# Will this change to a Trainium2 kernel pass its check?

The kernel runs 3 model parts in a row (lintf, moonenc, read2) on the 8 cores of one Trainium2 chip. It is written with Tile and Bass and kept as a source tree under src/, which a build step joins into one file. The check builds it, runs it in the instruction-level simulator with the race detector on, and compares the outputs with a reference. The source before the change passes.

## The change

~~~diff
--- a/src/lintf/program.py
+++ b/src/lintf/program.py
@@ -1,6 +1,7 @@
 from src.common import banks, exchange, warm
 from src.common.names import AF
-from src.lintf import merge, mix, mlp, norm1, project
+from src.lintf import late, merge, mix, mlp, norm1, project
+from src.lintf.config import LATE_WINDOWS
 from src.moonenc import program as moonenc
 from src.moonenc.project import tables
 from src.read2 import fill
@@ -95,7 +96,8 @@
     K.act.preload_act_table(AF.Exp)
     mlp.bias(K)
     mlp.total(K, 0)
-    fill.window(K, WINDOWS["part"])
+    K.pe.wait_ge(K.lm.pa, 2)
+    late.window(K, LATE_WINDOWS[0])
     for p in (1, 2, 3):
         mlp.total(K, p)
 
--- a/src/moonenc/program.py
+++ b/src/moonenc/program.py
@@ -20,7 +20,6 @@
     K.pool.sem_inc(T.vec, 1)
     for e in (K.pe, K.act, K.dve):
         e.wait_ge(T.vec, 6)
-    fill.wait_all(K, K.pe, WINDOWS["part"].stop)
     for l in range(2):
         if l == 0:
             x, moved = lintf_mlp.result(K)
@@ -29,8 +28,7 @@
             normed.centered(K, mlp.result(K), T.dvA, T.poA, C.DV_A)
         project.scaled(K, l)
         if l == 0:
-            late.window(K, LC.LATE_WINDOWS[0])
-            spin(4, 2)
+            spin(4, 5)
         else:
             fill.turns(K, WINDOWS["norm1"])
             spin(2, 1)
--- a/src/order.py
+++ b/src/order.py
@@ -6,10 +6,10 @@
 OWN = ("l.xo", "m.cos", "m.sin")
 REST = (
     ("lm", "land_mix", 16), ("lm", "out_mix", 16), "r.tab0",
-    ("lm", "land_h3", 16), ("lm", "out_h", 64), "r.tab1", "m.wq0", "m.wk0", "m.wv0",
-    ("lm", "land_p3", 16), ("lm", "out_p", 64), "m.wo0", "m.up00", "m.up01", "m.b_up0",
-    ("mm", "land_qkv0", 16), ("mm", "out_qkv0", 32), "m.dn00", "m.dn01", "m.wq1", "m.wk1", "m.wv1",
-    ("mm", "land_mix0", 16), ("mm", "out_mix0", 16), "r.tab2", "r.tab3",
+    ("lm", "land_h3", 16), ("lm", "out_h", 64), "m.wq0", "m.wk0", "m.wv0", "m.up00", "m.up01", "m.b_up0",
+    ("lm", "land_p3", 16), ("lm", "out_p", 64), "m.wo0", "r.tab1",
+    ("mm", "land_qkv0", 16), ("mm", "out_qkv0", 32), "m.dn00", "m.dn01", "r.tab2",
+    ("mm", "land_mix0", 16), ("mm", "out_mix0", 16), "m.wq1", "m.wk1", "m.wv1", "r.tab3",
     ("mm", "peC", 4), "m.wo1", ("mm", "peC", 9), "m.up10", "m.up11", "m.b_up1",
     ("mm", "land_qkv1", 16), ("mm", "out_qkv1", 32), "m.dn10", "m.dn11", "r.g_m", "r.g_out", "r.tab4",
     ("mm", "land_mix1", 16), ("mm", "out_mix1", 16), "r.gate", "r.up", "r.wd", "r.tab5",
--- a/src/read2/config.py
+++ b/src/read2/config.py
@@ -5,15 +5,14 @@
 SLOT = (2, 1, 3, 0, 4, 5)
 _WINDOWS = {
     "h": ((5, "dve"), (6, "dve"), (7, "dve"), (4, "act")),
-    "part": ((5, "act"), (6, "dve"), (3, "act")),
-    "mix0": ((2, "dve"),),
+    "mix0": ((2, "dve"), (3, "dve")),
     "norm1": ((5, "dve"), (6, "dve")),
     "qkv1": ((7, "act"), (0, "dve"), (1, "act")),
     "v1": ((4, "dve"),),
     "second1": ((7, "act"), (0, "dve")),
-    "h1": ((5, "act"), (7, "dve"), (6, "act"), (4, "dve"), (3, "act")),
+    "h1": ((5, "act"), (7, "dve"), (6, "act"), (4, "dve"), (3, "act"), (5, "dve")),
     "pt": ((6, "act"), (7, "dve"), (3, "act"), (2, "dve")),
-    "h2": ((6, "act"), (4, "dve"), (5, "act"), (7, "dve"), (3, "act")),
+    "h2": ((6, "act"), (4, "dve"), (5, "act"), (7, "dve"), (3, "act"), (6, "dve")),
 }
 _BLOCKS = [(g, b) for g in range(6) for b in range(4)]
 UNITS = _BLOCKS[:12] + [(0, 4), (1, 4), (2, 4)] + _BLOCKS[12:16] + [(3, 4)] + _BLOCKS[16:20] + [(4, 4)] + _BLOCKS[20:] + [(5, 4)]
~~~

## Review

The change drops the part window, moves late.window into src/lintf/program.py and reorders src/order.py. What does src/lintf/program.py show from line 40 on about the order of calls around the part window?

~~~text
$ cat -n src/lintf/program.py | sed -n '40,115p'
40	        mix.masked(K, 0, h)
41	    project.elu_act(K, 1)
42	    mix.states(K, 0)
43	    project.sums(K, 1, "v")
44	    project.v_out(K, 1)
45	    for s in "kq":
46	        project.elu_dve(K, 1, s)
47	    mix.scores(K, 1)
48	    mix.turned_k(K, 1)
49	    mix.outputs(K, 0)
50	    for h in range(2):
51	        mix.masked(K, 1, h)
52	    mix.states(K, 1)
53	    mix.divided(K, 0)
54	    spin(7, 1)
55	    mix.outputs(K, 1)
56	    mix.divided(K, 1)
57	    mix.turned(K, 0)
58	    merge.residual(K)
59	    spin(5, 2)
60	    mix.turned(K, 1)
61	    mix.send(K)
62	def run(K):
63	    def spin(bank, count):
64	        warm.spin(K.pe, K.c.ident, banks.bank(K.pairs, bank), count)
65	    start(K)
66	    spin(4, 15)
67	    heads(K, spin)
68	    merge.columns(K)
69	    spin(3, 8)
70	    merge.sums(K)
71	    spin(2, 10)
72	    merge.normed(K)
73	    merge.turned(K)
74	    merge.spread(K)
75	    merge.in_two(K)
76	    tables(K)
77	    moonenc.prepare(K)
78	    K.act.preload_act_table(AF.Gelu_apprx_tanh)
79	    spin(4, 2)
80	    fill.window(K, WINDOWS["h"])
81	    fill.wait_all(K, K.pe, WINDOWS["h"].stop)
82	    mlp.up(K, 0)
83	    mlp.up(K, 1)
84	    for i in (0, 1):
85	        mlp.down(K, i)
86	    mlp.send(K, 0)
87	    mlp.up(K, 2)
88	    mlp.up(K, 3)
89	    for i in (2, 3):
90	        mlp.down(K, i)
91	    mlp.send(K, 1)
92	    for i in (4, 5):
93	        mlp.down(K, i)
94	        mlp.send(K, i - 2)
95	    K.act.preload_act_table(AF.Exp)
96	    mlp.bias(K)
97	    mlp.total(K, 0)
98	    fill.window(K, WINDOWS["part"])
99	    for p in (1, 2, 3):
100	        mlp.total(K, p)
~~~

Lines 95 to 100 put the part window between mlp.total(K, 0) and the totals 1 to 3, with fill.window(K, WINDOWS["h"]) and its fill.wait_all at lines 80 and 81. What does src/moonenc/program.py do around the removed wait_all and late.window?

~~~text
$ cat -n src/moonenc/program.py | sed -n '1,80p'
1	from src.common import banks, warm
2	from src.lintf import config as LC
3	from src.lintf import late
4	from src.lintf import mlp as lintf_mlp
5	from src.moonenc import attend, mlp, normed, project
6	from src.moonenc import config as C
7	from src.read2 import fill
8	from src.read2.config import WINDOWS
9	def prepare(K):
10	    K.pool.memset(K.m.hM[96:, 3, :], 1.0).then_inc(K.mm.vec, 1)
11	    for n, t in enumerate((K.m.qT, K.m.kT)):
12	        K.pool.wait_ge(K.mm.vec, 3 + n)
13	        K.pool.memset(t[:], 0.0).then_inc(K.mm.vec, 1)
14	def run(K):
15	    M, T = K.m, K.mm
16	    def spin(bank, count):
17	        warm.spin(K.pe, K.c.ident, banks.bank(K.pairs, bank), count)
18	    for n, sends in (("ready", 1), ("mix", 1), ("h", 4)):
19	        K.pool.wait_ge(getattr(K.lm, "out_" + n), 16 * sends)
20	    K.pool.sem_inc(T.vec, 1)
21	    for e in (K.pe, K.act, K.dve):
22	        e.wait_ge(T.vec, 6)
23	    fill.wait_all(K, K.pe, WINDOWS["part"].stop)
24	    for l in range(2):
25	        if l == 0:
26	            x, moved = lintf_mlp.result(K)
27	            normed.centered(K, [(x, (K.lm.sm, 1))], T.dvA, T.poA, 0, moved)
28	        else:
29	            normed.centered(K, mlp.result(K), T.dvA, T.poA, C.DV_A)
30	        project.scaled(K, l)
31	        if l == 0:
32	            late.window(K, LC.LATE_WINDOWS[0])
33	            spin(4, 2)
34	        else:
35	            fill.turns(K, WINDOWS["norm1"])
36	            spin(2, 1)
37	        ready = [(T.dvA, 3)] if l == 0 else [(T.dvA, C.DV_A + 4), (T.acA, C.AC_A + 1)]
38	        normed.turned(K, M.hT, C.GAIN + 2 * l, 0, T.peA, T.acA, l * C.PE_A, *ready)
39	        if l:
40	            mlp.kept(K)
41	        spin(2 if l else 4, 2)
42	        project.sums(K, l)
43	        project.turn_by_position(K, l)
44	        if l == 0:
45	            late.window(K, LC.LATE_WINDOWS[1])
46	            late.send(K, 0)
47	            late.wait_all(K, K.pe, LC.LATE_WINDOWS[1].stop)
48	        else:
49	            fill.free(K)
50	            fill.out(K, WINDOWS["norm1"], "dve")
51	            K.pe.wait_ge(T.acC, C.AC_C)
52	            fill.window(K, WINDOWS["qkv1"])
53	            K.pe.wait_ge(T.acA, project.base_ac(l) + C.AC_A)
54	            fill.window(K, WINDOWS["v1"])
55	            fill.wait_all(K, K.pe, WINDOWS["v1"].stop)
56	        attend.run(K, l)
57	        if l == 0:
58	            late.window(K, LC.LATE_WINDOWS[2])
59	            fill.window(K, WINDOWS["mix0"])
60	            mlp.merge(K, l, lambda: (late.window(K, LC.LATE_WINDOWS[3]), spin(0, 5), fill.wait_all(K, K.pe, WINDOWS["mix0"].stop)))
61	            late.send(K, 1)
62	            late.wait_all(K, K.pe, 12)
63	        else:
64	            late.total(K, 1)
65	            mlp.merge(K, l, lambda: (fill.turns(K, WINDOWS["second1"]), spin(5, 3)))
66	            fill.out(K, WINDOWS["second1"], "act")
67	            fill.out(K, WINDOWS["second1"], "dve")
68	        mlp.hidden(K, l)
69	        fill.wait_all(K, K.pe, WINDOWS["second1" if l else "mix0"].stop)
70	        mlp.second(K, l)
~~~

What does src/lintf/late.py contain?

~~~text
$ grep -rnE . src/lintf/late.py
1:from src.common import banks, exchange, gaps, mm
2:from src.common.names import AF, OP, P
3:from src.lintf import config as C
4:def columns(n):
5:    return slice(C.NEXT + C.LATE_N * n, C.NEXT + C.LATE_N * (n + 1))
6:def window(K, units):
7:    pe, act, dve, L, M = K.pe, K.act, K.dve, K.l, K.lm
8:    for u in units:
9:        i, at = u // 2, columns(u % 2)
10:        for w in gaps.before(C.LATE, u):
11:            by = C.LATE[w][1]
12:            pe.wait_ge(M.bd if by == "dve" else M.ba, gaps.count(C.LATE, w + 1, by))
13:        acc = banks.bank(K.pairs, C.LATE[u][0])[:, : C.LATE_N]
14:        mm.chain(pe, acc, [(L.hid[:, m, i * P : (i + 1) * P], L.wd[:, m, at]) for m in range(4)]).then_inc(M.bp, 1)
15:        if C.LATE[u][1] == "dve":
16:            dve.wait_ge(M.bp, u + 1)
17:            dve.tensor_copy(L.part[:, i, at], acc).then_inc(M.bd, 1)
18:        else:
19:            act.wait_ge(M.bp, u + 1)
20:            act.activation(L.part[:, i, at], acc, AF.Copy).then_inc(M.ba, 1)
21:def send(K, half):
22:    pool, L, M = K.pool, K.l, K.lm
23:    pool.wait_ge(K.mm.land_qkv0, 16)
24:    pool.wait_ge(M.bd, gaps.count(C.LATE, 6 * half + 6, "dve"))
25:    pool.wait_ge(M.ba, gaps.count(C.LATE, 6 * half + 6, "act"))
26:    tiles, at = slice(3 * half, 3 * half + 3), slice(C.NEXT, C.D)
27:    mark = M.land_b1 if half else M.land_b0
28:    exchange.scatter(pool, L.got[:, tiles, at], L.part[:, tiles, at], mark, M.out_b, "R (S r) i c -> S (R r) i c", r=16)
29:def total(K, pair):
30:    pe, dve, L, M, c = K.pe, K.dve, K.l, K.lm, K.c
31:    pe.wait_ge(M.land_b0, 16)
32:    pe.wait_ge(M.land_b1, 16)
33:    row = slice(C.ROW_D, C.ROW_D + 1)
34:    for n in range(2):
35:        at = columns(n)
36:        pairs = [(c.ones[row, :96], c.rows[row, at])] + [(c.pick[:, 80 - 16 * i : 176 - 16 * i], L.got[:, i, at]) for i in range(6)]
37:        acc = banks.bank(K.pairs, 2 * pair + n)[:96, : C.LATE_N]
38:        mm.chain(pe, acc, pairs).then_inc(M.bs, 1)
39:        dve.wait_ge(M.bs, n + 1)
40:        dve.tensor_tensor(L.y[:, at], acc, L.x2[:, at], OP.add).then_inc(M.y, 1)
(43 lines in all)
~~~

Lines 6 to 20 of late.py show PE waiting only on earlier units of C.LATE for a bank, and L.part written without a wait on other readers. Which banks, engines and counts stand in src/lintf/mlp.py for mlp.down, send, total?

~~~text
$ cat -n src/lintf/mlp.py | sed -n '1,80p'
1	from src.common import banks, exchange, mm
2	from src.common.names import AF, OP, P
3	from src.common.stream import RING
4	from src.lintf import config as C
5	from src.order import N
6	DOWN = (7, 0, 1)
7	def up(K, p):
8	    pe, act, L, M, c = K.pe, K.act, K.l, K.lm, K.c.cols
9	    i, n = C.PIECES[p]
10	    if p == 0:
11	        for load in (N["l.wu0"], N["l.wu1"]):
12	            pe.wait_ge(K.ring[load % RING], 16 * (load // RING + 1))
13	    pe.wait_ge(getattr(M, f"land_h{p}"), 16)
14	    rows = L.h2A[:, 1024 * i : 1024 * (i + n)].rearrange("p (s i j r) -> p j i s r", s=8, i=n, j=8)
15	    for g in (2 * p, 2 * p + 1):
16	        if g >= 3:
17	            pe.wait_ge(M.hid, 2 * (g - 3) + 2)
18	        acc = banks.bank(K.pairs, 4 + g % 3)
19	        for k in range(2):
20	            m = 2 * (g % 2) + k
21	            out = acc[:, k * n * P : (k + 1) * n * P].rearrange("p (i s r) -> p i s r", i=n, r=16)
22	            last = mm.chain(pe, out, [(L.wu[:, j, :].rearrange("p (c m) -> p m c", m=4)[:, m, :], rows[:, j]) for j in range(8)])
23	        last.then_inc(M.up, 1)
24	        act.wait_ge(K.vec, 5)
25	        act.wait_ge(M.up, g + 1)
26	        for k in range(2):
27	            m = 2 * (g % 2) + k
28	            src = acc[:, k * n * P : (k + 1) * n * P]
29	            act.activation(L.hid[:, m, i * P : (i + n) * P], src, AF.Gelu_apprx_tanh, bias=c[:, C.B_UP + m : C.B_UP + m + 1]).then_inc(M.hid, 1)
30	def down(K, i):
31	    pe, act, dve, L, M = K.pe, K.act, K.dve, K.l, K.lm
32	    if i == 0:
33	        pe.wait_ge(K.ring[N["l.wd"] % RING], 16 * (N["l.wd"] // RING + 1))
34	    pe.wait_ge(M.hid, 4 * sum(first <= i for first, _ in C.PIECES))
35	    if i in (1, 2):
36	        pe.wait_ge(M.ac3, 4 + i)
37	    if i >= 3:
38	        pe.wait_ge(M.pd if i % 2 else M.pa, (i - 3) // 2 + 1)
39	    acc = banks.bank(K.pairs, DOWN[i % 3])[:, : C.NEXT]
40	    mm.chain(pe, acc, [(L.hid[:, m, i * P : (i + 1) * P], L.wd[:, m, : C.NEXT]) for m in range(4)]).then_inc(M.dn, 1)
41	    if i % 2 == 0:
42	        dve.wait_ge(M.dn, i + 1)
43	        dve.tensor_copy(L.part[:, i, : C.NEXT], acc).then_inc(M.pd, 1)
44	    else:
45	        act.wait_ge(M.dn, i + 1)
46	        act.activation(L.part[:, i, : C.NEXT], acc, AF.Copy).then_inc(M.pa, 1)
47	def send(K, p):
48	    pool, L, M = K.pool, K.l, K.lm
49	    i, n = C.SENDS[p]
50	    pool.wait_ge(M.pd, (i + n + 1) // 2)
51	    pool.wait_ge(M.pa, (i + n) // 2)
52	    dst, src = L.got[:, i : i + n, : C.NEXT], L.part[:, i : i + n, : C.NEXT]
53	    exchange.scatter(pool, dst, src, getattr(M, f"land_p{p}"), M.out_p, "R (S r) i c -> S (R r) i c", r=16)
54	def bias(K):
55	    pe, M, c = K.pe, K.lm, K.c
56	    pe.wait_ge(K.ring[N["l.b_mdown"] % RING], 16 * (N["l.b_mdown"] // RING + 1))
57	    pe.wait_ge(M.dv3, 10)
58	    pe.wait_ge(M.ac3, 4)
59	    row = slice(C.ROW_D, C.ROW_D + 1)
60	    pe.wait_ge(M.two, 2)
61	    pairs = [(c.ones[row, :96], c.rows[row, : C.NEXT])] + [(c.ident[:96, :96], x[:]) for x in K.l.x2s]
62	    mm.chain(pe, banks.bank(K.pairs, 2)[:96, : C.NEXT], pairs, stop=False)
63	def total(K, p):
64	    pe, L, M = K.pe, K.l, K.lm
65	    i0, n = C.SENDS[p]
66	    pe.wait_ge(getattr(M, f"land_p{p}"), 16)
67	    last = p == len(C.SENDS) - 1
68	    pairs = [(K.c.pick[:, 80 - 16 * i : 176 - 16 * i], L.got[:, i, : C.NEXT]) for i in range(i0, i0 + n)]
69	    m = mm.chain(pe, banks.bank(K.pairs, 2)[:96, : C.NEXT], pairs, start=False, stop=last)
70	    if last:
71	        m.then_inc(M.sm, 1)
72	def result(K):
73	    act, L, M = K.act, K.l, K.lm
74	    acc = banks.bank(K.pairs, 2)[:96, : C.NEXT]
75	    def moved(semaphore, count):
76	        act.wait_ge(semaphore, count)
77	        act.activation(L.y[:, : C.NEXT], acc, AF.Copy).then_inc(M.y, 1)
78	    return acc, moved
~~~

Which banks and engines does src/lintf/config.py give each late unit?

~~~text
$ grep -rnE . src/lintf/config.py
1:D, TILES, KB, EPS = 1024, 6, 8, 1e-5
2:HALF = 384
3:OWN = 96
4:PIECES = ((0, 1), (1, 1), (2, 2), (4, 2))
5:SENDS = ((0, 2), (2, 2), (4, 1), (5, 1))
6:NEXT, LATE_N = 416, 304
7:LATE = ((5, "act"), (7, "act"), (6, "act"), (5, "act"), (7, "dve"), (6, "act"), (5, "dve"), (7, "dve"), (4, "act"), (5, "dve"), (7, "act"), (6, "act"))
8:LATE_WINDOWS = (range(0, 3), range(3, 7), range(7, 10), range(10, 12))
9:G_A, B_A, G_M, B_M = ([4 * j + v for j in range(8)] for v in range(4))
10:B_UP = 48
11:VEC, VEC_UP = 0, 64
12:ROW_O, ROW_D, ROW_QK = 0, 32, 96
~~~

Late units 0 to 2 use banks 5, 7, 6; mlp.down(3) uses DOWN[0], bank 7, and raises M.pa to 2, so that wait covers bank 7. The read2 windows lose part and gain three units. How does src/read2/fill.py compute banks, waits and slots per unit?

~~~text
$ grep -rnE . src/read2/fill.py
1:from src.common import banks, gaps, mm
2:from src.common.names import AF, P
3:from src.common.stream import RING
4:from src.read2 import config as C
5:from src.order import N
6:def wait_all(K, engine, units):
7:    engine.wait_ge(K.rm.fd, gaps.count(C.FILL, units, "dve"))
8:    engine.wait_ge(K.rm.fa, gaps.count(C.FILL, units, "act"))
9:def free(K):
10:    K.pool.wait_ge(K.lm.out_b, 16 * 2)
11:    K.pool.sem_inc(K.mm.vec, 1)
12:    for e in (K.act, K.dve):
13:        e.wait_ge(K.mm.vec, 7)
14:def turns(K, units):
15:    pe, R = K.pe, K.r
16:    for u in units:
17:        g, b = C.UNITS[u]
18:        for w in gaps.before(C.FILL, u):
19:            by = C.FILL[w][1]
20:            pe.wait_ge(K.rm.fd if by == "dve" else K.rm.fa, gaps.count(C.FILL, w + 1, by))
21:        load = N[f"r.tab{g}"]
22:        pe.wait_ge(K.ring[load % RING], 16 * (load // RING + 1))
23:        out = banks.half(K.pairs, C.FILL[u][0])
24:        if b < 4:
25:            pairs = [(out[:, t * P : (t + 1) * P], R.tab[:, g * C.TILES + t, b * P : (b + 1) * P]) for t in range(C.TILES)]
26:        else:
27:            pairs = [(out[64 * (t // 4) : 64 * (t // 4) + 64, (t % 4) * P : (t % 4 + 1) * P], R.tab[:, g * C.TILES + t, 512:]) for t in range(C.TILES)]
28:        mm.turn(pe, K.c.ident, pairs).then_inc(K.rm.fp, 1)
29:def out(K, units, engine):
30:    R = K.r
31:    for u in units:
32:        if C.FILL[u][1] != engine:
33:            continue
34:        g, b = C.UNITS[u]
35:        src = banks.half(K.pairs, C.FILL[u][0])
36:        dst, src = (R.tabT[:, C.SLOT[g], b, :], src) if b < 4 else (R.tab4[:, g, :], src[:, :512])
37:        if engine == "dve":
38:            K.dve.wait_ge(K.rm.fp, u + 1)
39:            K.dve.tensor_copy(dst, src).then_inc(K.rm.fd, 1)
40:        else:
(46 lines in all)
~~~

The hazard left open is bank 3 in mix0. In what order does fill.window issue turns and copies?

~~~text
$ cat -n src/read2/fill.py | sed -n '28,60p'
28	        mm.turn(pe, K.c.ident, pairs).then_inc(K.rm.fp, 1)
29	def out(K, units, engine):
30	    R = K.r
31	    for u in units:
32	        if C.FILL[u][1] != engine:
33	            continue
34	        g, b = C.UNITS[u]
35	        src = banks.half(K.pairs, C.FILL[u][0])
36	        dst, src = (R.tabT[:, C.SLOT[g], b, :], src) if b < 4 else (R.tab4[:, g, :], src[:, :512])
37	        if engine == "dve":
38	            K.dve.wait_ge(K.rm.fp, u + 1)
39	            K.dve.tensor_copy(dst, src).then_inc(K.rm.fd, 1)
40	        else:
41	            K.act.wait_ge(K.rm.fp, u + 1)
42	            K.act.activation(dst, src, AF.Copy).then_inc(K.rm.fa, 1)
43	def window(K, units):
44	    turns(K, units)
45	    out(K, units, "act")
46	    out(K, units, "dve")
~~~

Lines 43 to 46 of fill.py issue every turn of a window ahead of its copies. For the new bank 3 unit in mix0, which waits and banks does src/moonenc/mlp.py hold in merge and hidden?

~~~text
$ cat -n src/moonenc/mlp.py | sed -n '1,80p'
1	from src.common import banks, mm, norm, warm
2	from src.common.names import AF, OP, P
3	from src.common.stream import RING
4	from src.moonenc import config as C
5	from src.moonenc import normed
6	from src.order import N
7	def wait_load(K, name):
8	    n = N["m." + name]
9	    K.pe.wait_ge(K.ring[n % RING], 16 * (n // RING + 1))
10	def in_two(K, n, *ready):
11	    pool, M, T = K.pool, K.m, K.mm
12	    hi, lo = M.xs[2 * n : 2 * n + 2]
13	    for semaphore, count in ready:
14	        pool.wait_ge(semaphore, count)
15	    pool.tensor_copy(hi[:], M.x[:]).then_inc(T.poC, 1)
16	    pool.wait_ge(T.poC, 2 + 2 * n)
17	    pool.tensor_tensor(lo[:], M.x[:], hi[:], OP.subtract).then_inc(T.poC, 1)
18	def opened(K, n):
19	    K.pe.wait_ge(K.mm.poC, 3 + 2 * n)
20	    return [(K.c.ident[: C.OWN, : C.OWN], x) for x in K.m.xs[2 * n : 2 * n + 2]]
21	def halves(K, pair):
22	    return [(slice(n * C.HALF, (n + 1) * C.HALF), banks.bank(K.pairs, k)[: C.OWN, : C.HALF]) for n, k in enumerate(pair)]
23	def merge(K, l, meanwhile):
24	    pe, act, dve, M, T = K.pe, K.act, K.dve, K.m, K.mm
25	    pe0, ac0, dv0 = l * C.PE_C, l * C.AC_C, l * C.DV_C
26	    sums = halves(K, C.PROJ)
27	    pe.wait_ge(K.lm.y, 3 if l else 1)
28	    opening = opened(K, 1) if l else [(K.c.ident[: C.OWN, : C.OWN], M.x0)]
29	    for at, acc in sums:
30	        mm.chain(pe, acc, [(one, x[:, at]) for one, x in opening], stop=False)
31	    pe.wait_ge(T.land_mix[l], 16)
32	    x = M.mixA[:].rearrange("p s e -> p (s e)").rearrange("p (c b) -> p b c", b=4)
33	    for n in range(2):
34	        out = banks.half(K.pairs, 6 * n)
35	        mm.turn(pe, K.c.ident, [(out[: C.KP, b * C.OWN : (b + 1) * C.OWN], x[:, 2 * n + b, :]) for b in range(2)]).then_inc(T.peC, 1)
36	    for n, engine in enumerate((dve, act)):
37	        src, dst = banks.half(K.pairs, 6 * n)[: C.KP, : 2 * C.OWN], M.mT[:, 2 * n : 2 * n + 2, :].rearrange("p b t -> p (b t)")
38	        engine.wait_ge(T.peC, pe0 + n + 1)
39	        if n == 0:
40	            dve.tensor_copy(dst, src).then_inc(T.dvC, 1)
41	        else:
42	            act.activation(dst, src, AF.Copy).then_inc(T.acC, 1)
43	    wait_load(K, f"wo{l}")
44	    pe.wait_ge(T.dvC, dv0 + 1)
45	    pe.wait_ge(T.acC, ac0 + 1)
46	    for n, (at, acc) in enumerate(sums):
47	        mm.chain(pe, acc, [(M.mT[:, b, :], M.w["o"][:, b, at]) for b in range(C.KB)], start=False).then_inc(T.peC, 1)
48	        dve.wait_ge(T.peC, pe0 + 3 + n)
49	        norm.moments(dve, M.st[:, n : n + 1], acc, C.HALF).then_inc(T.dvC, 1)
50	        act.wait_ge(T.dvC, dv0 + 2 + n)
51	        moved = act.activation(M.x[:, at], acc, AF.Copy)
52	    moved.then_inc(T.acC, 1)
53	    meanwhile()
54	    normed.rows(K, M.x[:], T.dvC, T.poC, l * C.PO_C, dv0 + 2, (T.acC, ac0 + 2))
55	    if l == 0:
56	        in_two(K, 0, (T.acC, ac0 + 2))
57	    normed.turned(K, M.hM, C.GAIN + 2 * l + 1, 1, T.peC, T.acC, pe0 + 4, (T.dvC, dv0 + 6))
58	def hidden(K, l):
59	    pe, act, M, T = K.pe, K.act, K.m, K.mm
60	    for name in (f"up{l}0", f"up{l}1", f"b_up{l}"):
61	        wait_load(K, name)
62	    warm.spin(pe, K.c.ident, banks.bank(K.pairs, 6), 2)
63	    m = 0
64	    for g, count in enumerate(C.UP):
65	        acc = banks.bank(K.pairs, 4 + g)
66	        for n in range(count):
67	            for b in normed.ORDER:
68	                if m + n == 0:
69	                    normed.wait_block(K, b, (T.dvC, l * C.DV_C + 6), (T.acC, l * C.AC_C + 2))
70	                k = C.KP + (b == C.KB - 1)
71	                w = M.up[:k, b, :].rearrange("p (c m) -> p m c", m=C.HB)[:, m + n, :]
72	                out = acc[:, n * C.OWN : (n + 1) * C.OWN]
73	                last = pe.matmul(out, w, M.hM[:k, b, :], start=b == 0, stop=b == 3, skip_group_check=True)
74	        last.then_inc(T.peC, 1)
75	        act.wait_ge(T.peC, l * C.PE_C + 7 + g)
76	        dst = M.hid[:, m : m + count, :].rearrange("p m t -> p (m t)")
77	        act.activation(dst, acc[:, : count * C.OWN], AF.Gelu_apprx_tanh).then_inc(T.acC, 1)
78	        m += count
79	    act.preload_act_table(AF.Exp)
80	def second(K, l):
~~~

merge writes banks.half 0 and 6 and the two banks of C.PROJ, hidden writes banks from 4 on, and no fill wait precedes line 30. Does C.PROJ or another table of src/moonenc/config.py hold bank 3?

~~~text
$ grep -rnE . src/moonenc/config.py
1:D, HEADS, E, TILES, OWN, EPS = 416, 8, 52, 6, 96, 1e-5
2:KB, KP, HB = 4, 104, 13
3:HID = 1664
4:SCALE = 0.138675049
5:UP = (5, 5, 3)
6:ON_ACT = (1, 4)
7:GAIN, VEC = 32, 32
8:ROW = 64
9:PE_A, AC_A, DV_A, PO_A = 5, 5, 13, 3
10:PE_B, AC_B, DV_B = 4, 1, 5
11:PE_C, AC_C, DV_C, PO_C = 11, 8, 8, 5
12:HALF = 208
13:PROJ, SECOND = (1, 3), ((7, 4), (0, 1))
~~~

C.PROJ is (1, 3): line 30 of src/moonenc/mlp.py writes bank 3 after a wait on lm.y 1, and no PE wait for the dve copy of unit 5 is seen ahead of that write; the mix0 waits of src/moonenc/program.py stand at lines 60 (in meanwhile) and 69. Which banks does src/moonenc/attend.py use, and who reads bank 3?

~~~text
$ cat -n src/moonenc/attend.py | sed -n '1,80p'
1	from src.common import banks, exchange, mm, softmax, warm
2	from src.common.names import AF, OP, P
3	from src.moonenc import config as C
4	def heads(K, l):
5	    pe, act, dve, M, T = K.pe, K.act, K.dve, K.m, K.mm
6	    x, pe0 = M.qkvA, l * C.PE_B
7	    pe.wait_ge(T.land_qkv[l], 16)
8	    k0, k1, q0, q1 = (banks.half(K.pairs, n)[:52] for n in (4, 5, 7, 6))
9	    for out, tiles, cols in ((k0, range(3), slice(52, 104)), (k1, range(3, 6), slice(52, 104)), (q0, range(1), slice(0, 52)), (q1, range(1, 6), slice(0, 52))):
10	        pairs = [(out[:, n * P : (n + 1) * P], x[:, i, cols]) for n, i in enumerate(tiles)]
11	        mm.turn(pe, K.c.ident, pairs).then_inc(T.peB, 1)
12	    act.wait_ge(T.peB, pe0 + 2)
13	    act.activation(M.kT[:52, 384:], k1[:, :384], AF.Copy).then_inc(T.acB, 1)
14	    for n, (dst, src) in enumerate(((M.kT[:52, :384], k0[:, :384]), (M.qT[:52, :P], q0[:, :P]), (M.qT[:52, P:], q1[:, : 5 * P]))):
15	        dve.wait_ge(T.peB, pe0 + (1, 3, 4)[n])
16	        dve.tensor_copy(dst, src).then_inc(T.dvB, 1)
17	def moved(l, i):
18	    on_act = sum(t <= i for t in C.ON_ACT)
19	    return l * len(C.ON_ACT) + on_act, l * (6 - len(C.ON_ACT)) + i + 1 - on_act
20	def scores(K, l, i):
21	    pe, M, T = K.pe, K.m, K.mm
22	    if i < 2:
23	        pe.wait_ge(T.dvB, l * C.DV_B + 2 + i)
24	        pe.wait_ge(T.acB, l * C.AC_B + 1)
25	    if i >= 2:
26	        pe.wait_ge(T.ex, 6 * l + i - 1)
27	    for n in range(2):
28	        out = K.pairs[i % 2][:, n, :384]
29	        last = pe.matmul(out, M.qT[:, i * P : (i + 1) * P], M.kT[:, n * 384 : (n + 1) * 384], start=True, stop=True)
30	    last.then_inc(T.sc, 1)
31	def row_max(K, l, i):
32	    K.dve.wait_ge(K.mm.sc, 6 * l + i + 1)
33	    softmax.minus_max(K.dve, K.m.nm[:, i : i + 1], K.pairs[i % 2][:, :, :384]).then_inc(K.mm.mx, 1)
34	def weights(K, l, i):
35	    act, M, T = K.act, K.m, K.mm
36	    act.wait_ge(T.mx, 6 * l + i + 1)
37	    if i >= 2:
38	        act.wait_ge(T.tn, 6 * l + i - 1)
39	    pr = M.pr[:, i % 2, :].rearrange("p (n k) -> p n k", n=2)
40	    softmax.exps(act, pr, K.pairs[i % 2][:, :, :384], M.nm[:, i : i + 1], M.rs[:, i : i + 1]).then_inc(T.ex, 1)
41	def turned(K, l, i):
42	    pe, T = K.pe, K.mm
43	    pe.wait_ge(T.ex, 6 * l + i + 1)
44	    if i >= 2:
45	        a, d = moved(l, i - 2)
46	        pe.wait_ge(T.eva, a)
47	        pe.wait_ge(T.evd, d)
48	    out = banks.half(K.pairs, 4 + i % 2)
49	    pr = K.m.pr[:, i % 2, :]
50	    mm.turn(pe, K.c.ident, [(out[:, t * P : (t + 1) * P], pr[:, t * P : (t + 1) * P]) for t in range(6)]).then_inc(T.tn, 1)
51	def out_of_psum(K, l, i):
52	    T, src, dst = K.mm, banks.half(K.pairs, 4 + i % 2)[:, :768], K.m.pT[:, i % 2].rearrange("p t q -> p (t q)")
53	    engine = K.act if i in C.ON_ACT else K.dve
54	    engine.wait_ge(T.tn, 6 * l + i + 1)
55	    if i >= 2:
56	        engine.wait_ge(T.va, 6 * l + i - 1)
57	    if i in C.ON_ACT:
58	        K.act.activation(dst, src, AF.Copy).then_inc(T.eva, 1)
59	    else:
60	        K.dve.tensor_copy(dst, src).then_inc(T.evd, 1)
61	def values(K, l, i):
62	    pe, M, T = K.pe, K.m, K.mm
63	    a, d = moved(l, i)
64	    pe.wait_ge(T.eva, a)
65	    pe.wait_ge(T.evd, d)
66	    if i == 0:
67	        pe.wait_ge(T.land_v[l], 16)
68	    out = banks.bank(K.pairs, 6)[:, i * 52 : (i + 1) * 52]
69	    mm.chain(pe, out, [(M.pT[:, i % 2, t, :], M.qkvA[:, t, 104:156]) for t in range(6)]).then_inc(T.va, 1)
70	def divided(K, l):
71	    dve, pool, M, T = K.dve, K.pool, K.m, K.mm
72	    dve.wait_ge(T.ex, 6 * l + 6)
73	    dve.reciprocal(M.rs[:], M.rs[:]).then_inc(T.dvB, 1)
74	    dve.wait_ge(T.va, 6 * l + 6)
75	    dve.wait_ge(T.dvB, l * C.DV_B + 4)
76	    out = banks.bank(K.pairs, 6)[:, :312].rearrange("p (i e) -> p i e", e=52)
77	    dve.tensor_tensor(M.mix[:], out, M.rs[:].unsqueeze(2).to_broadcast([P, 6, 52]), OP.mult).then_inc(T.dvB, 1)
78	    pool.wait_ge(T.dvB, l * C.DV_B + 5)
79	    exchange.scatter(pool, M.mixA[:], M.mix[:], T.land_mix[l], getattr(T, f"out_mix{l}"), "R (S r) i e -> S (i r) R e", r=16)
80	def run(K, l):
~~~

In src/moonenc/program.py the first late.wait_all stands at line 47, behind normed.turned and project.sums: which banks and waits do centered and turned in src/moonenc/normed.py use?

~~~text
$ cat -n src/moonenc/normed.py | sed -n '1,75p'
1	from src.common import banks, mm, norm
2	from src.common.names import AF, OP
3	from src.moonenc import config as C
4	def rows(K, x, dv, po, po0, dv0, ready):
5	    dve, pool, M = K.dve, K.pool, K.m
6	    var = M.mv[:, 1:2]
7	    dve.wait_ge(dv, dv0 + 1)
8	    dve.bn_aggr(M.mv[:], M.st[:]).then_inc(dv, 1)
9	    dve.wait_ge(dv, dv0 + 2)
10	    dve.tensor_scalar(var, var, C.EPS, None, OP.add).then_inc(dv, 1)
11	    pool.wait_ge(dv, dv0 + 3)
12	    norm.inverse(pool, M.rstd[:], var, K.c.half[: C.OWN]).then_inc(po, 1)
13	    dve.wait_ge(*ready)
14	    dve.wait_ge(po, po0 + 1)
15	    norm.center(dve, M.xh[:], x, M.mv[:, 0:1], M.rstd[:]).then_inc(dv, 1)
16	def centered(K, parts, dv, po, dv0, moved=None):
17	    dve, act, pool, M = K.dve, K.act, K.pool, K.m
18	    mean, var, two = M.mv[:, 0:1], M.mv[:, 1:2], len(parts) > 1
19	    for n, (x, ready) in enumerate(parts):
20	        dve.wait_ge(*ready)
21	        last = norm.moments(dve, M.st[:, n : n + 1], x, x.shape[-1])
22	    last.then_inc(dv, 1)
23	    dve.wait_ge(dv, dv0 + 1)
24	    dve.bn_aggr(M.mv[:], M.st[:, : len(parts)]).then_inc(dv, 1)
25	    dve.wait_ge(dv, dv0 + 2)
26	    x, width = parts[0][0], parts[0][0].shape[-1]
27	    if moved:
28	        moved(dv, dv0 + 1)
29	        dve.wait_ge(K.lm.y, 1)
30	        x = M.x0
31	    if two:
32	        dve.tensor_scalar(M.nmean[:], mean, -1.0, None, OP.mult).then_inc(dv, 1)
33	        act.wait_ge(dv, dv0 + 3)
34	        act.activation(M.xh[:, width:], parts[1][0], AF.Identity, bias=M.nmean[:]).then_inc(K.mm.acA, 1)
35	    dve.tensor_scalar(M.xh[:, :width], x, mean, None, OP.subtract).then_inc(dv, 1)
36	    if not two:
37	        dve.tensor_scalar(M.nmean[:], mean, -1.0, None, OP.mult).then_inc(dv, 1)
38	    dve.tensor_scalar(var, var, C.EPS, None, OP.add).then_inc(dv, 1)
39	    pool.wait_ge(dv, dv0 + 5)
40	    norm.inverse(pool, M.rstd[:], var, K.c.half[: C.OWN]).then_inc(po, 1)
41	def turned(K, out, gain, pair, pe, ac, pe0, *ready):
42	    x = K.m.xh[:].rearrange("p (c b) -> p b c", b=4)
43	    for semaphore, count in ready:
44	        K.pe.wait_ge(semaphore, count)
45	    dv = ready[0][0]
46	    for n in range(2):
47	        bank = banks.half(K.pairs, 2 * pair + n)
48	        pairs = [(bank[: C.KP, b * C.OWN : (b + 1) * C.OWN], x[:, 2 * n + b, :]) for b in range(2)]
49	        mm.turn(K.pe, K.c.ident, pairs).then_inc(pe, 1)
50	    for n, engine, mark in ((0, K.dve, dv), (1, K.act, ac)):
51	        bank = banks.half(K.pairs, 2 * pair + n)
52	        engine.wait_ge(pe, pe0 + n + 1)
53	        for b in range(2):
54	            src, dst = bank[: C.KP, b * C.OWN : (b + 1) * C.OWN], out[: C.KP, 2 * n + b, :]
55	            at = gain + 4 * (2 * n + b)
56	            g = K.c.cols[: C.KP, at : at + 1]
57	            if n == 0:
58	                K.dve.tensor_scalar(dst, src, g, None, OP.mult).then_inc(mark, 1)
59	            else:
60	                K.act.activation(dst, src, AF.Copy, scale=g).then_inc(mark, 1)
61	ORDER = (0, 2, 1, 3)
62	def wait_block(K, b, dv, ac):
63	    (semaphore, count), n = (dv, b) if b < 2 else (ac, b - 2)
64	    K.pe.wait_ge(semaphore, count + n + 1)
~~~

At layer 0 centered writes no bank and reads bank 2 alone (src/lintf/mlp.py line 74), and turned uses banks 0 and 1 for pair 0, so there those lines touch none of late banks 5 to 7. Do bank(k) and half(k) in src/common/banks.py map index 3 to the same PSUM bytes?

~~~text
$ grep -rnE . src/common/banks.py
1:from src.common.names import BF, F32, P
2:def place(nc):
3:    return [nc.alloc_psum_tensor(f"pair{k}", [P, 2, 512], F32) for k in range(4)]
4:def bank(pairs, k):
5:    return pairs[k // 2][:, k % 2, :]
6:def half(pairs, k):
7:    return pairs[k // 2][:, k % 2, :].bitcast(BF)
~~~

Bank and half of index 3 are the same PSUM row, and lm.y reaches 1 at src/lintf/mlp.py line 77 during centering. The open question for the check: does the bank 3 overlap in mix0 show as a race?

## Verdict

1. mix0 gains unit 5 on (3, "dve"); part goes, late window 0 moves up, loads are reordered.
2. Late window 0: pa 2 covers down(3) in bank 7; down(4) waits for hid, covering banks 5 and 6. Columns from 416 on lie outside the down sends.
3. Bank 3 before the turn: attend.turned(5) makes PE wait for T.ex (attend.py 43), so the score reads are over.
4. Bank 3 after it: fill.window issues both turns on PE, then the dve copies, which wait for rm.fp (fill.py 38, 39). On PE, merge follows. It waits for lm.y 1, already raised during centering (lintf/mlp.py 77), and writes bank 1, then bank 3 with start=True (moonenc/mlp.py 27 to 30), because C.PROJ is (1, 3). The wait on rm.fd stands in meanwhile (line 53; program.py 60), behind that write. Nothing orders the dve read of unit 5 with this PE write. Before, bank 2 alone was filled there, and merge leaves bank 2 until normed.turned, after the wait. This should fire.
5. Outcome: data race on bank 3.

Forecast: data race.

## The check

~~~text
tile_stack_lintf_moonenc_read2.py: 41 modules, 1891 lines
E   concourse.bass_interp.WorkerRaceCondition: Worker process crashed during simulation: 1 (exit code 1), 2 (exit code 1), 3 (exit code 1), 4 (exit code 1), 5 (exit code 1), 6 (exit code 1), 7 (exit code 1), 8 (exit code 1)
E   Worker 1 raised bass_rust.PsumBankConflict: PSUM bank conflict (core 0): DVE READ(pair1) and the earlier PE WRITE(pair1) both use PSUM bank 3, partitions 0-31, and nothing orders them: the earlier instruction is PE instruction #670 and engine DVE is only synchronized with PE instructions through #668. Two engines may not access one 2048-byte PSUM bank within the same 32-partition quadrant at the same time, reads included and whether or not their bytes overlap (here partitions 0-95 on PE and 0-127 on DVE): the bank is one single-ported RAM per partition and the hardware does not arbitrate. On trn2 the NEFF runs to completion and NRT reports TRAINIUM_NC_ERROR_TYPE_PSUM_COLLISION (NRT_EXEC_COMPLETED_WITH_ERR, code 1004), a colliding read can return corrupted data and a colliding Activation or DVE write is mostly dropped; measured for every pairing of a PE write, an Activation read or write and a DVE read or write in one block, clean across quadrants and across banks. Order the two with a semaphore wait, or put them on different banks. (neuron-cc's scheduler fences such pairs, in a p
E   Prior Instruction I-1650 :  PE Matmult out=[dt.float32@pair1_set+512:[[1024, 96], [1, 208]]] in=[dt.bfloat16@timed_kernel/l_y_134_set+208:[[1024, 96], [1, 208]], dt.bfloat16@timed_kernel/c_ident_94_set:[[128, 96], [1, 96]]] start_tensor_calc=True stop_tensor_calc=False tile_size=(128, 128) tile_position=(0, 0)  layer=timed_kernel
E   Current Instruction I-1647 : DVE TensorCopy wait:S[r_fp]>=6 out=[dt.bfloat16@timed_kernel/r_tabT_184_set+5120:[[24576, 128], [1, 1024]]] in=[dt.bfloat16@pair1_set+1024:[[2048, 128], [1, 1024]]]  update:S[r_fd]++1 layer=timed_kernel
E   Prior WRITE AP: PhysicalAccessPattern(ap=[[1024, 96], [1, 208]], offset=512, dtype=dt.float32, dynamic_ap_info=None, memref='pair1', memsetref='pair1_set', shape_register=None, bass_ap=None)
E   Current READ AP: PhysicalAccessPattern(ap=[[2048, 128], [1, 1024]], offset=1024, dtype=dt.bfloat16, dynamic_ap_info=None, memref='pair1', memsetref='pair1_set', shape_register=None, bass_ap=None)
E   Prior Instruction Traceback:
E     File "test_sim_stack_lintf_moonenc_read2.py", line 1161, in test_tile_stack_lintf_moonenc_read2
E       _rtest()
E     File "test_sim_stack_lintf_moonenc_read2.py", line 867, in test_tile_stack_lintf_moonenc_read2
E       _ret = tile_stack_lintf_moonenc_read2_kernel(tc, ins, outs)
E     File "src/main.py:12, in tile_stack_lintf_moonenc_read2_kernel
E       schedule__run(tc, ins, outs)
E     File "src/schedule.py:64, in schedule__run
E       moonenc_program__run(K)
E     File "src/moonenc/program.py:58, in moonenc_program__run
E       moonenc_mlp__merge(K, l, lambda: (lintf_late__window(K, lintf_config__LATE_WINDOWS[3]), spin(0, 5), read2_fill__wait_all(K, K.pe, read2_config__WINDOWS["mix0"].stop)))
E     File "src/moonenc/mlp.py:30, in moonenc_mlp__merge
E       common_mm__chain(pe, acc, [(one, x[:, at]) for one, x in opening], stop=False)
E     File "src/common/mm.py:4, in common_mm__chain
E       last = pe.matmul(out, lhsT, rhs, start=start and n == 0, stop=stop and n == len(pairs) - 1, skip_group_check=True)
E   Current Instruction Traceback:
E     File "test_sim_stack_lintf_moonenc_read2.py", line 1161, in test_tile_stack_lintf_moonenc_read2
E       _rtest()
E     File "test_sim_stack_lintf_moonenc_read2.py", line 867, in test_tile_stack_lintf_moonenc_read2
E       _ret = tile_stack_lintf_moonenc_read2_kernel(tc, ins, outs)
E     File "src/main.py:12, in tile_stack_lintf_moonenc_read2_kernel
E       schedule__run(tc, ins, outs)
E     File "src/schedule.py:64, in schedule__run
E       moonenc_program__run(K)
E     File "src/moonenc/program.py:57, in moonenc_program__run
E       read2_fill__window(K, read2_config__WINDOWS["mix0"])
E     File "src/read2/fill.py:46, in read2_fill__window
E       read2_fill__out(K, units, "dve")
E     File "src/read2/fill.py:39, in read2_fill__out
E       K.dve.tensor_copy(dst, src).then_inc(K.rm.fd, 1)
E   (The other workers' errors are in this exception's `raised`, and on stderr.)
1 failed
~~~

## Finding the cause

The conflict is PE's write of bank 3 at moonenc/mlp.py line 30 against the dve read of r_fp 6, as the trace said. Whether other workers report another conflict was not shown. Which raised errors and conflicts does check.log hold?

~~~text
$ grep -rnE 'Conflict|Race|raised|conflict' check.log
477:E   concourse.bass_interp.WorkerRaceCondition: Worker process crashed during simulation: 1 (exit code 1), 2 (exit code 1), 3 (exit code 1), 4 (exit code 1), 5 (exit code 1), 6 (exit code 1), 7 (exit code 1), 8 (exit code 1)
478:E   Worker 1 raised bass_rust.PsumBankConflict: PSUM bank conflict (core 0): DVE READ(pair1) and the earlier PE WRITE(pair1) both use PSUM bank 3, partitions 0-31, and nothing orders them: the earlier instruction is PE instruction #670 and engine DVE is only synchronized with PE instructions through #668. Two engin
518:E   (The other workers' errors are in this exception's `raised`, and on stderr.)
~~~

All eight workers are listed as crashed, but only Worker 1's message, the bank 3 conflict, is printed; the matching lines of check.log do not show the errors of the others. This patch puts the second mix0 unit on bank 2, where gaps.before adds a PE wait for the first copy. Does the kernel then get through the check?

The message names a PE Matmult into pair1 offset 512 (bank 3), from moonenc/mlp.py line 30, and the dve TensorCopy waiting for r_fp 6 (fill.py line 39), with nothing ordering them. The change gave mix0 the unit (3, "dve"), unit 5. Its turn raises rm.fp to 6 and dve may start reading bank 3. PE goes straight on into merge, whose wait for lm.y 1 was met during centering, and opens the sums of C.PROJ, banks 1 and 3. The PE wait for rm.fd comes in meanwhile, line 53, after that write. On bank 2 the unit waits through gaps.before for unit 4's copy: rm.fd 4, three dve units of h plus one. merge next uses bank 2 in normed.turned, line 57, behind the mix0 wait_all.

~~~diff
--- a/src/read2/config.py
+++ b/src/read2/config.py
@@ -5,7 +5,7 @@
 SLOT = (2, 1, 3, 0, 4, 5)
 _WINDOWS = {
     "h": ((5, "dve"), (6, "dve"), (7, "dve"), (4, "act")),
-    "mix0": ((2, "dve"), (3, "dve")),
+    "mix0": ((2, "dve"), (2, "dve")),
     "norm1": ((5, "dve"), (6, "dve")),
     "qkv1": ((7, "act"), (0, "dve"), (1, "act")),
     "v1": ((4, "dve"),),
~~~

The check should pass: the bank 3 conflict should be gone, PE waits for rm.fd 4 before the second turn in bank 2, and the dve copy of unit 4 does not depend on that turn, so no cycle arises. The least certain point is bank 6 at the end of h2, whose later users were not read.

~~~text
tile_stack_lintf_moonenc_read2.py: 41 modules, 1891 lines
Relative error of output 0 in the simulator: 3.094e-03
Relative error of output 1 in the simulator: 3.559e-03
Relative error of output 2 in the simulator: 9.280e-03
1 passed
~~~

## Why

The change gave the mix0 window in src/read2/config.py a second unit, (3, "dve"). Its dve copy waits for r_fp 6 in src/read2/fill.py, while PE goes on into merge in src/moonenc/mlp.py. C.PROJ in src/moonenc/config.py is (1, 3), so line 30 of merge writes bank 3; the mix0 wait on rm.fd comes later, in meanwhile at line 53. Worker 1 reported a PSUM bank conflict between these two instructions, under WorkerRaceCondition. With that unit moved to bank 2 as the sole edit, the check passed. The move also added a PE wait on rm.fd for the first copy, so the runs do not separate the two effects. In these runs, mix0 passed with every unit on bank 2, which merge writes after the mix0 wait, and failed with one on bank 3, which merge opened before it.

Read before the verdict: src/lintf/program.py:40-115, src/moonenc/program.py:1-80, src/lintf/mlp.py:1-80, src/read2/fill.py:28-60, src/moonenc/mlp.py:1-80, src/moonenc/attend.py:1-80, src/moonenc/normed.py:1-75.
